# Will this change to a Trainium2 kernel pass its check?

The kernel runs 3 model parts in a row (loftr, wavlm, wan) on the 8 cores of one Trainium2 chip. It is written with Tile and Bass and kept as a source tree under src/, which a build step joins into one file. The check builds it, runs it in the instruction-level simulator with the race detector on, and compares the outputs with a reference. The source before the change passes.

## The change

~~~diff
--- a/src/common/vectors.py
+++ b/src/common/vectors.py
@@ -1,14 +1,17 @@
 from src.common.arena import Buf
 from src.common.types import BF16, F32
 from src.loftr.config import COLUMN_VECTORS as LOFTR
+from src.loftr.config import OWN_VECTORS
 from src.wan.config import COLUMN_VECTORS as WAN
 from src.wavlm.config import COLUMN_VECTORS as WAVLM
-BANKS = {"first": LOFTR, "later": WAVLM + WAN}
+BANKS = {"first": LOFTR, "own": OWN_VECTORS, "later": WAVLM + WAN}
 SIZES = {name: sum(e[1] for e in entries) for name, entries in BANKS.items()}
 BUFS = [
     Buf("vec.rows_first", (128,), BF16, "start", "start"),
+    Buf("vec.rows_own", (128,), BF16, "start", "start"),
     Buf("vec.rows_later", (128,), BF16, "start", "loftr.down"),
     Buf("vec.cols_first", (SIZES["first"],), F32, "start", "loftr.up"),
+    Buf("vec.cols_own", (SIZES["own"],), F32, "start", "loftr.up"),
     Buf("vec.cols_later", (SIZES["later"],), F32, "start", "wan.end"),
 ]
 class Vectors:
--- a/src/loftr/attention.py
+++ b/src/loftr/attention.py
@@ -56,60 +56,61 @@
         root = k.sbuf("loftr.root")[:, 0 : (hi - lo) * PART].rearrange("p (t m) -> p t m", m=PART)
         k.nc.scalar.activation(root, total, ACT.Ln, bias=k.consts.value(FLOOR))
         k.nc.scalar.activation(root, root, ACT.Exp, scale=-1.0)
-        out = self.mix[:].rearrange("p s (j t) -> p t (s j)", t=TILES)[:, lo:hi, :]
-        k.nc.vector.tensor_tensor(out, mix, root, ALU.mult)
+        out = self.mix[:].rearrange("p s (t j) -> p t s j", t=TILES)[:, lo:hi, :, :]
+        k.nc.vector.tensor_tensor(out, *(x.rearrange("p t (s j) -> p t s j", s=8) for x in (mix, root)), ALU.mult)
 def heads(k):
     q = Qkv(k)
-    dve, pool = k.nc.vector, k.nc.gpsimd
     q.moments(0)
     q.moments(1)
-    q.roots(0)
+    q.roots(0, 1)
+    k.vectors.turn("first")
+    q.moments(2)
+    q.roots(2)
+    q.scalar_moments(3)
+    q.normalize(0)
+    q.normalize(1)
+    q.turn(0)
+    q.moments(4)
+    q.roots(4)
+    q.columns(0)
+    q.normalize(2)
+    q.normalize(3)
+    q.normalize(4)
+    q.project(0, "k")
+    q.turn(1)
+    q.project(0, "qv")
     biases(k)
-    q.moments(2)
-    q.normalize(0, dve)
-    q.normalize(1, pool)
-    q.turn(0)
-    q.moments(3)
-    q.roots(1)
-    q.columns(0)
-    q.normalize(2, dve)
-    q.normalize(3, pool)
-    q.moments(4)
-    q.roots(2)
-    q.project(0)
-    q.turn(1)
     q.exponents(0, "k")
     q.exponents(0, "q")
-    q.normalize(4, dve)
     q.turn(2)
     q.store(0, "k")
     q.store(0, "q")
-    q.values(0)
     k.live["loftr.heads"] = q
 def attend(k):
     q, a = k.live["loftr.heads"], Attention(k)
     q.columns(1)
+    q.values(0)
     q.columns(2)
     a.key_rows(0)
     a.scores(0)
     q.project(1)
+    q.exponents(1, "k")
+    q.exponents(1, "q")
     a.states(0)
     q.project(2)
-    q.exponents(1, "k")
-    q.exponents(1, "q")
     q.store(1, "k")
     q.store(1, "q")
     q.values(1)
     a.values(0)
     a.key_rows(1)
     a.scores(1)
-    a.divide(0)
     q.exponents(2, "k")
     q.exponents(2, "q")
+    a.states(1)
+    a.divide(0)
     q.store(2, "k")
     q.store(2, "q")
     q.values(2)
-    a.states(1)
     a.values(1)
     a.scores(2)
     a.states(2)
--- a/src/loftr/config.py
+++ b/src/loftr/config.py
@@ -7,9 +7,10 @@
 EPS = 1e-5
 FLOOR = 1e-6
 COLUMN_VECTORS = (
-    ("loftr_g_a", 6, 128, None), ("loftr_b_a", 6, 128, None), ("loftr_b_q", 1, 128, own_heads), ("loftr_b_k", 1, 128, own_heads),
+    ("loftr_g_a", 6, 128, None), ("loftr_b_a", 6, 128, None),
     ("loftr_g_m", 6, 128, None), ("loftr_b_m", 6, 128, None), ("loftr_b_mup", 12, 128, None),
 )
+OWN_VECTORS = (("loftr_b_q", 1, 128, own_heads), ("loftr_b_k", 1, 128, own_heads))
 ROW_BIASES = ("b_o", "b_mdown")
 SHARDS = {}
 
--- a/src/loftr/load.py
+++ b/src/loftr/load.py
@@ -1,7 +1,7 @@
 from src.common.consts import causal_table
 from src.common.own import own_heads, own_tokens
 from src.common.stream import Load
-from src.common.types import PART
+from src.common.types import CHUNK, PART
 from src.loftr.config import ROW_BIASES, TILES
 LOADS = [
     *(Load(f"loftr.w_{name}", own=128) for name in "kqv"), Load("loftr.w_o"), Load("loftr.w_mup:0"), Load("loftr.w_mup:1"),
@@ -14,16 +14,17 @@
 def rows(k, batch):
     k.live["loftr.x"] = x = k.sbuf("loftr.x")
     for i in range(TILES):
-        batch.add(x, x[i::TILES, :], k.ins["loftr_x"][own_tokens(k.pids[batch.queue], i), :])
+        batch.add(x, x[CHUNK * i : CHUNK * i + CHUNK, :], k.ins["loftr_x"][own_tokens(k.pids[batch.queue], i), :])
 def small(k, batch):
     nc, t = k.nc, k.live
     t["loftr.rows"], t["loftr.causal"] = rows, mask = k.sbuf("loftr.rows"), k.sbuf("loftr.causal")
     nc.gpsimd.memset(rows[0:3, :], 0.0)
     for i, name in enumerate(ROW_BIASES):
         batch.add(rows, rows[i : i + 1, :], k.ins["loftr_" + name].rearrange("(o c) -> o c", o=1))
-    own = k.ins["loftr_b_v"].rearrange("(o c) -> o c", o=1)[:, own_heads(k.pids[batch.queue], 128)]
-    batch.add(rows, rows[2:3, 0:128], own)
     batch.add(mask, mask[:], nc.inline_tensor(causal_table(), name="loftr_causal")[:, :])
     t["loftr.v"] = v = k.sbuf("loftr.v")
     nc.gpsimd.memset(v[:], 1.0)
+def own(k, batch):
+    rows = k.live["loftr.rows"]
+    batch.add(rows, rows[2:3, 0:128], k.ins["loftr_b_v"].rearrange("(o c) -> o c", o=1)[:, own_heads(k.pids[batch.queue], 128)])
 
--- a/src/loftr/mlp.py
+++ b/src/loftr/mlp.py
@@ -1,4 +1,4 @@
-from src.common.exchange import ROWS, SLOTS
+from src.common.exchange import SLOTS
 from src.common.linear import accumulate, row_bias
 from src.common.norm import layer_stats, normalize
 from src.common.transpose import columns_with_gain, rows_to_columns
@@ -54,10 +54,10 @@
         for i in range(3):
             at = slice(384 * n + i * 128, 384 * n + (i + 1) * 128)
             nc.tensor.transpose(ps[:, i, :], y[:, at], k.consts.ident[0:TOKENS, 0:TOKENS])
-        of_block, out = (x.rearrange("p k (j t) -> p k j t", j=16) for x in (ps[:], yT[:, 3 * n : 3 * n + 3, :]))
-        nc.vector.tensor_copy(out, of_block[:, :, :, 0:4])
+        of_block = ps[:].rearrange("p k (t j) -> p k j t", j=16)[:, :, :, 0:4]
+        nc.vector.tensor_copy(yT[:, 3 * n : 3 * n + 3, :].rearrange("p k (j t) -> p k j t", j=16), of_block)
     k.exchange.send(0, SLOTS, yT[:].rearrange("p k t -> p (k t)"))
-    k.exchange.send(1, ROWS, y[:], sizes=dict(t=5, j=16))
+    k.exchange.send(1, dict(repeat="R (t j) c -> S (R j) t c"), y[:], sizes=dict(t=5, j=16))
     k.exchange.close()
 def output(k):
     k.nc.sync.dma_start(out=k.outs[0].rearrange("(t p) c -> p t c", p=128), in_=k.live["loftr.y_all"][:])
--- a/src/loftr/plan.py
+++ b/src/loftr/plan.py
@@ -12,6 +12,7 @@
     Buf("loftr.causal", (128,), BF16, "start", "loftr.attn"),
     Buf("loftr.x_all", (D,), BF16, "start", "loftr.attn", bufs=TILES),
     Buf("loftr.x", (D,), BF16, "start", "loftr.out", rows=TOKENS),
+    Buf("loftr.junk", (D,), BF16, "loftr.qkv", "loftr.qkv"),
     Buf("loftr.hT", (6, TILES * PART), BF16, "loftr.qkv", "loftr.attn"),
     Buf("loftr.e", (256,), F32, "loftr.qkv", "loftr.attn", bufs=4),
     Buf("loftr.qT", (TILES * PART,), BF16, "loftr.qkv", "loftr.attn"),
--- a/src/loftr/qkv.py
+++ b/src/loftr/qkv.py
@@ -20,13 +20,23 @@
         for n in range(2):
             nc.vector.bn_stats(raw[:, n, :], self.x[i][:, D // 2 * n : D // 2 * (n + 1)])
         nc.vector.bn_aggr(self.stat[g][0][:, i % 2, :], raw[:])
-    def roots(self, g):
-        n = GROUPS[g][1] - GROUPS[g][0]
-        mv, rstd = self.stat[g]
-        inverse_root(self.k, rstd[:, 0:n], mv[:, 0:n, 1], EPS)
-    def normalize(self, i, engine):
+    def roots(self, *tiles):
+        mv, rstd = self.stat[tiles[0] // 2]
+        at = slice(tiles[0] % 2, tiles[-1] % 2 + 1)
+        inverse_root(self.k, rstd[:, at], mv[:, at, 1], EPS)
+    def scalar_moments(self, i):
+        k, nc, x, junk = self.k, self.k.nc, self.x[i][:], self.k.sbuf("loftr.junk")
         mv, rstd = self.stat[i // 2]
-        normalize(self.k, self.x[i][:], self.x[i][:], mv[:, i % 2, 0:1], rstd[:, i % 2 : i % 2 + 1], engine)
+        mean, root = mv[:, i % 2, 0:1], rstd[:, i % 2 : i % 2 + 1]
+        sums, minus = k.small("loftr_sums", [128, 2]), k.small("loftr_minus", [128, 1])
+        nc.scalar.activation(junk[:], x, ACT.Copy, accum_out=sums[:, 0:1])
+        nc.scalar.activation(minus[:], sums[:, 0:1], ACT.Copy, scale=-1.0 / D)
+        nc.scalar.activation(mean, sums[:, 0:1], ACT.Copy, scale=1.0 / D)
+        nc.scalar.activation(junk[:], x, ACT.Square, bias=minus[:], accum_out=sums[:, 1:2])
+        inverse_root(k, root, sums[:, 1:2], EPS, 1.0 / D)
+    def normalize(self, i):
+        mv, rstd = self.stat[i // 2]
+        normalize(self.k, self.x[i][:], self.x[i][:], mv[:, i % 2, 0:1], rstd[:, i % 2 : i % 2 + 1])
     def turn(self, g):
         k, (lo, hi) = self.k, GROUPS[g]
         self.banks[g] = banks = [k.psum([128, 3, (hi - lo) * PART], BF16) for _ in range(2)]
@@ -44,17 +54,19 @@
                     nc.vector.tensor_scalar(out, bank[:, n, :], gain[:, at], bias[:, at], op0=ALU.mult, op1=ALU.add)
                 else:
                     nc.scalar.activation(out, bank[:, n, :], ACT.Identity, bias=bias[:, at], scale=gain[:, at])
-    def project(self, g):
+    def project(self, g, names="kqv"):
         k, nc, t, (lo, hi) = self.k, self.k.nc, self.k.live, GROUPS[g]
-        if hi - lo == 1:
-            bank = k.psum([128, 3, PART])
-            views = bank[:, 0, :], bank[:, 1, :], bank[:, 2:3, :]
-        else:
-            views = k.psum([128, (hi - lo) * PART])[:], k.psum([128, (hi - lo) * PART])[:], k.psum([128, hi - lo, PART])[:]
-        self.ps |= {(g, name): view for name, view in zip("kqv", views)}
-        for name in "kq":
-            accumulate(nc, self.ps[g, name], [(t["loftr.w_" + name][:, f, :], self.hT[:, f, span(g)]) for f in range(6)])
-        for i in range(lo, hi):
+        if "k" in names:
+            if hi - lo == 1:
+                bank = k.psum([128, 3, PART])
+                views = bank[:, 0, :], bank[:, 1, :], bank[:, 2:3, :]
+            else:
+                views = k.psum([128, (hi - lo) * PART])[:], k.psum([128, (hi - lo) * PART])[:], k.psum([128, hi - lo, PART])[:]
+            self.ps |= {(g, name): view for name, view in zip("kqv", views)}
+        for name in names:
+            if name != "v":
+                accumulate(nc, self.ps[g, name], [(t["loftr.w_" + name][:, f, :], self.hT[:, f, span(g)]) for f in range(6)])
+        for i in range(lo, hi) if "v" in names else ():
             pairs = [(self.hT[:, f, i * PART : (i + 1) * PART], t["loftr.w_v"][:, f, :]) for f in range(6)]
             accumulate(nc, self.ps[g, "v"][:, i - lo, :], [row_bias(k, t["loftr.rows"], 3, 2, 0, 128, PART), *pairs])
     def exponents(self, g, name):
@@ -69,7 +81,7 @@
         out = self.k.live["loftr.v"][:, GROUPS[g][0] : GROUPS[g][1], :, 0:64]
         self.k.nc.scalar.copy(out, self.ps.pop((g, "v")).rearrange("p t (h c) -> p t h c", h=2))
 def biases(k):
-    k.vectors.turn("first")
+    k.vectors.turn("own")
     one = k.small("loftr_b1", [128, 2])
     k.live["loftr.b1"] = [one[:, 0:1], one[:, 1:2]]
     for n, name in enumerate("kq"):
--- a/src/schedule.py
+++ b/src/schedule.py
@@ -15,9 +15,9 @@
 LOGS, EXPS, GELU = "natural_log_exp_and_others", "exp_and_others", "gelu_apprx_tanh_and_others"
 WORK = {
     "start": (
-        loftr_load.tokens, batch("first", "scalar", ident, vectors_of("first"), loftr_load.small),
-        tables(LOGS), load("loftr.w_k", "loftr.w_q", "loftr.w_v"), batch("rows", "sync", loftr_load.rows),
-        load("loftr.w_o", "loftr.w_mup:0", "loftr.w_mup:1"),
+        loftr_load.tokens, tables(LOGS), batch("first", "scalar", ident, vectors_of("first"), loftr_load.small),
+        load("loftr.w_k"), batch("own", "sync", vectors_of("own"), loftr_load.own), load("loftr.w_q", "loftr.w_v", "loftr.w_o"),
+        batch("rows", "sync", loftr_load.rows), load("loftr.w_mup:0", "loftr.w_mup:1"),
         batch("later", "sync", vectors_of("later"), wavlm_load.small, other_tables, wan_load.small, wavlm_load.positions),
         opened("loftr.mix"), fill(4),
     ),
--- a/src/wavlm/out.py
+++ b/src/wavlm/out.py
@@ -8,7 +8,7 @@
     k.live["wavlm.x"] = x = k.sbuf("wavlm.x")
     for h, _ in halves.HALVES:
         for t in range(4):
-            k.nc.sync.dma_start(out=x[64 * h + t : 64 * h + 64 : 4, :], in_=k.live["loftr.y"][t::5, HALF * h : HALF * (h + 1)])
+            k.nc.sync.dma_start(out=x[64 * h + t : 64 * h + 64 : 4, :], in_=k.live["loftr.y"][16 * t : 16 * t + 16, HALF * h : HALF * (h + 1)])
 def out_projection(k):
     nc, t = k.nc, k.live
     t["wavlm.z"], t["wavlm.xn"] = z, xn = k.sbuf("wavlm.z"), k.sbuf("wavlm.xn")
~~~

## Review

The change reorders the token rows, splits a vector bank and adds a scalar-engine moments path. How does the unchanged qkv.py allocate its statistics, PSUM banks and roots before the change?

~~~text
$ cat -n src/loftr/qkv.py | sed -n '1,76p'
1	from src.common.linear import accumulate, row_bias
2	from src.common.norm import inverse_root, normalize
3	from src.common.types import ACT, ALU, BF16, PART
4	from src.loftr.config import D, EPS
5	GROUPS = ((0, 2), (2, 4), (4, 5))
6	def span(g):
7	    lo, hi = GROUPS[g]
8	    return slice(lo * PART, hi * PART)
9	class Qkv:
10	    def __init__(self, k):
11	        t = k.live
12	        self.k, self.x, self.hT = k, t["loftr.x_all"], k.sbuf("loftr.hT")
13	        t["loftr.qT"], t["loftr.kT"] = k.sbuf("loftr.qT"), k.sbuf("loftr.kT")
14	        self.stat, self.banks, self.ps, self.e = {}, {}, {}, {}
15	    def moments(self, i):
16	        k, nc, g = self.k, self.k.nc, i // 2
17	        if i % 2 == 0:
18	            self.stat[g] = k.small("loftr_mv", [128, 2, nc.vector.BN_AGGR_DIM]), k.small("loftr_rstd", [128, 2])
19	        raw = k.small("loftr_raw", [128, 2, nc.vector.BN_STATS_DIM])
20	        for n in range(2):
21	            nc.vector.bn_stats(raw[:, n, :], self.x[i][:, D // 2 * n : D // 2 * (n + 1)])
22	        nc.vector.bn_aggr(self.stat[g][0][:, i % 2, :], raw[:])
23	    def roots(self, g):
24	        n = GROUPS[g][1] - GROUPS[g][0]
25	        mv, rstd = self.stat[g]
26	        inverse_root(self.k, rstd[:, 0:n], mv[:, 0:n, 1], EPS)
27	    def normalize(self, i, engine):
28	        mv, rstd = self.stat[i // 2]
29	        normalize(self.k, self.x[i][:], self.x[i][:], mv[:, i % 2, 0:1], rstd[:, i % 2 : i % 2 + 1], engine)
30	    def turn(self, g):
31	        k, (lo, hi) = self.k, GROUPS[g]
32	        self.banks[g] = banks = [k.psum([128, 3, (hi - lo) * PART], BF16) for _ in range(2)]
33	        for i in range(lo, hi):
34	            at = slice((i - lo) * PART, (i - lo + 1) * PART)
35	            for f in range(6):
36	                k.nc.tensor.transpose(banks[f // 3][:, f % 3, at], self.x[i][:, f * 128 : (f + 1) * 128], k.consts.ident)
37	    def columns(self, g):
38	        k, nc = self.k, self.k.nc
39	        gain, bias = k.vectors["loftr_g_a"], k.vectors["loftr_b_a"]
40	        for b, bank in enumerate(self.banks.pop(g)):
41	            for n in range(3):
42	                at, out = slice(3 * b + n, 3 * b + n + 1), self.hT[:, 3 * b + n, span(g)]
43	                if b == 1:
44	                    nc.vector.tensor_scalar(out, bank[:, n, :], gain[:, at], bias[:, at], op0=ALU.mult, op1=ALU.add)
45	                else:
46	                    nc.scalar.activation(out, bank[:, n, :], ACT.Identity, bias=bias[:, at], scale=gain[:, at])
47	    def project(self, g):
48	        k, nc, t, (lo, hi) = self.k, self.k.nc, self.k.live, GROUPS[g]
49	        if hi - lo == 1:
50	            bank = k.psum([128, 3, PART])
51	            views = bank[:, 0, :], bank[:, 1, :], bank[:, 2:3, :]
52	        else:
53	            views = k.psum([128, (hi - lo) * PART])[:], k.psum([128, (hi - lo) * PART])[:], k.psum([128, hi - lo, PART])[:]
54	        self.ps |= {(g, name): view for name, view in zip("kqv", views)}
55	        for name in "kq":
56	            accumulate(nc, self.ps[g, name], [(t["loftr.w_" + name][:, f, :], self.hT[:, f, span(g)]) for f in range(6)])
57	        for i in range(lo, hi):
58	            pairs = [(self.hT[:, f, i * PART : (i + 1) * PART], t["loftr.w_v"][:, f, :]) for f in range(6)]
59	            accumulate(nc, self.ps[g, "v"][:, i - lo, :], [row_bias(k, t["loftr.rows"], 3, 2, 0, 128, PART), *pairs])
60	    def exponents(self, g, name):
61	        nc, ps = self.k.nc, self.ps[g, name]
62	        self.e[g, name] = e = self.k.sbuf("loftr.e")[:, 0 : ps.shape[1]]
63	        nc.vector.tensor_scalar(e, ps, self.k.vectors["loftr_b_" + name], 0.0, op0=ALU.add, op1=ALU.min)
64	        nc.scalar.activation(e, e, ACT.Exp)
65	    def store(self, g, name):
66	        out, one = self.k.live[f"loftr.{name}T"][:, span(g)], self.k.live["loftr.b1"]["kq".index(name)]
67	        self.k.nc.vector.scalar_tensor_tensor(out, self.ps.pop((g, name)), one, self.e.pop((g, name)), op0=ALU.add, op1=ALU.max)
68	    def values(self, g):
69	        out = self.k.live["loftr.v"][:, GROUPS[g][0] : GROUPS[g][1], :, 0:64]
70	        self.k.nc.scalar.copy(out, self.ps.pop((g, "v")).rearrange("p t (h c) -> p t h c", h=2))
71	def biases(k):
72	    k.vectors.turn("first")
73	    one = k.small("loftr_b1", [128, 2])
74	    k.live["loftr.b1"] = [one[:, 0:1], one[:, 1:2]]
75	    for n, name in enumerate("kq"):
76	        k.nc.vector.tensor_scalar_add(one[:, n : n + 1], k.vectors["loftr_b_" + name], 1.0)
~~~

How does Vectors.turn use the row and column buffers, and which names does it look up?

~~~text
$ cat -n src/common/vectors.py | sed -n '1,43p'
1	from src.common.arena import Buf
2	from src.common.types import BF16, F32
3	from src.loftr.config import COLUMN_VECTORS as LOFTR
4	from src.wan.config import COLUMN_VECTORS as WAN
5	from src.wavlm.config import COLUMN_VECTORS as WAVLM
6	BANKS = {"first": LOFTR, "later": WAVLM + WAN}
7	SIZES = {name: sum(e[1] for e in entries) for name, entries in BANKS.items()}
8	BUFS = [
9	    Buf("vec.rows_first", (128,), BF16, "start", "start"),
10	    Buf("vec.rows_later", (128,), BF16, "start", "loftr.down"),
11	    Buf("vec.cols_first", (SIZES["first"],), F32, "start", "loftr.up"),
12	    Buf("vec.cols_later", (SIZES["later"],), F32, "start", "wan.end"),
13	]
14	class Vectors:
15	    def __init__(self, k):
16	        self.k, self.at, self.banks = k, {}, {}
17	    def add(self, bank, batch):
18	        k = self.k
19	        self.banks[bank] = rows, cols = k.sbuf("vec.rows_" + bank), k.sbuf("vec.cols_" + bank)
20	        k.nc.vector.memset(rows[:], 0.0)
21	        at = 0
22	        for name, n, width, own in BANKS[bank]:
23	            src = k.ins[name]
24	            if len(src.shape) == 2:
25	                src = src.rearrange("o c -> (o c)")
26	            src = src.rearrange("(r p) -> r p", p=width)
27	            if own:
28	                src = src[own(k.pids[batch.queue], n), :]
29	            batch.add(rows, rows[at : at + n, 0:width], src)
30	            while name in self.at:
31	                name += "+"
32	            self.at[name] = (cols, at, n)
33	            at += n
34	    def turn(self, bank):
35	        nc, (rows, cols) = self.k.nc, self.banks.pop(bank)
36	        ps = self.k.psum([128, 128], BF16)
37	        nc.tensor.transpose(ps[:], rows[:], self.k.consts.ident)
38	        nc.vector.tensor_copy(cols[:], ps[:, 0 : SIZES[bank]])
39	    def tile(self, name):
40	        return self.at[name][0]
41	    def __getitem__(self, name):
42	        cols, at, n = self.at[name]
43	        return cols[:, at : at + n]
~~~

vectors.py showed that turn reads the row tile, takes one PSUM tile and writes the column tile, and that rows_first has the lifetime start to start although heads calls turn. How do arena.py stages decide the addresses and the overlap of such tiles?

~~~text
$ cat -n src/common/arena.py | sed -n '1,58p'
1	import re
2	from dataclasses import dataclass
3	from src.common.stages import at
4	from src.common.types import F32, PART
5	SBUF_BYTES = 209_000
6	BANK = 2048
7	@dataclass(frozen=True)
8	class Buf:
9	    name: str
10	    shape: tuple
11	    dtype: object
12	    first: str
13	    last: str
14	    bufs: int = 1
15	    rows: int = PART
16	    @property
17	    def bytes(self):
18	        n = 4 if self.dtype == F32 else 2
19	        for d in self.shape:
20	            n *= d
21	        return -(-n // 32) * 32
22	    def meets(self, other):
23	        return at(self.first) <= at(other.last) and at(other.first) <= at(self.last)
24	def place(bufs):
25	    placed = []
26	    for b in sorted(bufs, key=lambda b: (-b.bytes * b.bufs, b.name)):
27	        size, low = b.bytes * b.bufs, 0
28	        for start, end, _ in sorted((s, e, o.name) for s, e, o in placed if b.meets(o)):
29	            if start - low >= size:
30	                break
31	            low = max(low, end)
32	        placed.append((low, low + size, b))
33	    top = max(e for _, e, _ in placed)
34	    assert top <= SBUF_BYTES, f"the plan needs {top} bytes of a partition"
35	    return {b.name: s for s, _, b in placed}, top
36	class Live(dict):
37	    def __init__(self, bufs):
38	        super().__init__()
39	        self.bufs, self.stage = bufs, "start"
40	    def __getitem__(self, name):
41	        b = self.bufs.get(name)
42	        assert b is None or at(b.first) <= at(self.stage) <= at(b.last), f"{name} in {self.stage}: planned for {b.first} ... {b.last}"
43	        return super().__getitem__(name)
44	class Arena:
45	    def __init__(self, tc, pool, psum, bufs):
46	        self.tc, self.pool, self.banks = tc, pool, psum
47	        self.bufs = {b.name: b for b in bufs}
48	        assert len(self.bufs) == len(bufs), "two buffers of one name"
49	        self.offsets, self.top = place(bufs)
50	        self.live = Live(self.bufs)
51	    def sbuf(self, name, rows=None):
52	        b = self.bufs[name]
53	        assert at(b.first) <= at(self.live.stage) <= at(b.last), f"{name} taken in {self.live.stage}: planned for {b.first} ... {b.last}"
54	        shape = [rows or b.rows, *b.shape]
55	        return self.pool.tile(shape, b.dtype, name=re.sub(r"\W", "_", name), tag=name, bufs=b.bufs, offset=self.offsets[name])
56	    def psum(self, shape, dtype=F32, kind="one"):
57	        return self.banks.tile(shape, dtype, name="ps_" + kind, tag=kind, **KINDS[kind])
58	KINDS = {"one": dict(offset=0, bufs=7), "warm": dict(offset=7 * BANK, bufs=1)}
~~~

The change showed a reordered start list in schedule.py. Which full list of stages and work items stands in the unchanged schedule.py?

~~~text
$ cat -n src/schedule.py | sed -n '1,80p'
1	from concourse import mybir
2	from src.common import consts, vectors, warm
3	from src.common.kernel import Kernel
4	from src.common.stages import STAGES
5	from src.common.steps import batch, close, fill, ident, load, opened, other_tables, step, tables, turn_vectors, vectors_of
6	from src.loftr import attention, load as loftr_load, mlp, plan as loftr_plan
7	from src.wan import attention as wan_attention, cross, enter, fold, load as wan_load, memory, mlp as wan_mlp, mod
8	from src.wan import out as wan_out, plan as wan_plan, qkv as wan_qkv, rope
9	from src.wavlm import attention as wavlm_attention, load as wavlm_load, mlp as wavlm_mlp, out as wavlm_out
10	from src.wavlm import plan as wavlm_plan, qkv as wavlm_qkv
11	PLAN = [*consts.BUFS, *warm.BUFS, *vectors.BUFS, *loftr_plan.BUFS, *wavlm_plan.BUFS, *wan_plan.BUFS]
12	LOADS = [*loftr_load.LOADS, *wavlm_load.LOADS, *wan_load.LOADS]
13	EXCHANGES = {**loftr_plan.EXCHANGES, **wavlm_plan.EXCHANGES, **wan_plan.EXCHANGES}
14	ORDERED = {getattr(mybir.EngineType, e) for e in ("SP", "PE", "DVE", "Activation")}
15	LOGS, EXPS, GELU = "natural_log_exp_and_others", "exp_and_others", "gelu_apprx_tanh_and_others"
16	WORK = {
17	    "start": (
18	        loftr_load.tokens, batch("first", "scalar", ident, vectors_of("first"), loftr_load.small),
19	        tables(LOGS), load("loftr.w_k", "loftr.w_q", "loftr.w_v"), batch("rows", "sync", loftr_load.rows),
20	        load("loftr.w_o", "loftr.w_mup:0", "loftr.w_mup:1"),
21	        batch("later", "sync", vectors_of("later"), wavlm_load.small, other_tables, wan_load.small, wavlm_load.positions),
22	        opened("loftr.mix"), fill(4),
23	    ),
24	    "loftr.qkv": (attention.heads,),
25	    "loftr.attn": (
26	        attention.attend, load("loftr.w_mdown:0", "loftr.w_mdown:1", "wavlm.w_q", "wavlm.w_k", "wavlm.w_v"),
27	        opened("loftr.y"), fill(2),
28	    ),
29	    "loftr.out": (mlp.out_projection, fill(1)),
30	    "loftr.up": (tables(GELU), mlp.up),
31	    "loftr.down": (mlp.down, tables(LOGS), opened("wavlm.mix"), turn_vectors, rope.tables, fill(1.5)),
32	    "wavlm.qkv": (load("wavlm.w_o", "wavlm.w_up", "wavlm.w_down", "wan.w_mod/a"), wavlm_out.load_residual, batch("gains", "sync", wavlm_load.gains), load("wan.w_ck"), wavlm_qkv.qkv),
33	    "wavlm.attn": (
34	        wavlm_attention.attend,
35	        opened("wavlm.h2"), fill(3),
36	    ),
37	    "wavlm.out": (wavlm_out.out_projection,),
38	    "wavlm.gather": (
39	        wavlm_out.gather_rows, close, batch("memory", "sync", wan_load.memory, gate="wavlm.h2"), load("wan.w_k", "wan.w_q", "wan.w_v"), mlp.output, opened("wavlm.parts"),
40	        wavlm_out.residual_rows, tables(EXPS), mod.silu, step(mod.modulation, "a"), tables(GELU), fill(4),
41	    ),
42	    "wavlm.mlp": (wavlm_mlp.mlp, step(mod.send, "a", 1), close, opened("wan.x"), tables(LOGS)),
43	    "wan.mod": (load("wan.w_mod/b"), memory.columns, memory.keys),
44	    "wan.memory": (),
45	    "wavlm.reduce": (wavlm_mlp.reduce, fill(0.5)),
46	    "wavlm.end": (),
47	    "wan.x": (fold.round_bias, step(mod.gain, 1), enter.enter, load("wan.w_o:0", "wan.w_o:1"), opened("wan.stats")),
48	    "wan.values": (fold.biases, step(fold.weights, "k"), step(fold.weights, "q"), step(mod.modulation, "b")),
49	    "wan.qk": (
50	        wan_qkv.rows_copy, step(fold.weights, "v"), step(wan_qkv.project, "k"), step(rope.send_stats, "stat_k", "cstat"), step(mod.send, "b", 2), close,
51	        opened("wan.stats_q", "b"), step(wan_qkv.project, "q"), step(rope.send_stats, "stat_q"), close, opened("wan.mix"),
52	        load("wan.w_cv", "wan.w_cq:0", "wan.w_cq:1"), enter.residual,
53	    ),
54	    "wan.v": (
55	        step(wan_qkv.values, (0,)), step(rope.turn, "q", 0), step(rope.turn, "q", 1), step(rope.turn, "k", 0), step(rope.turn, "k", 1),
56	        step(wan_qkv.values, (1,)), rope.key_scale, step(rope.scale_key, 0), step(rope.scale_key, 1), step(wan_qkv.values, (2,)),
57	    ),
58	    "wan.rope": (rope.query_scale,),
59	    "wan.attn": (wan_attention.attend, memory.scale_keys, memory.values),
60	    "wan.gates": (memory.send, close, load("wan.w_co:0", "wan.w_co:1", "wan.w_up", "wan.w_down"), opened("wan.h2"), mod.gates, step(mod.gain, 4)),
61	    "wan.out": (wan_out.out_projection, fill(1)),
62	    "wan.queries": (cross.queries, wan_out.out_residual, fill(1)),
63	    "wan.cross": (cross.cross,),
64	    "wan.crossout": (wan_out.cross_out, fill(0.5)),
65	    "wan.gather": (wan_out.gather_rows, enter.send_output, close, opened("wan.parts"), tables(GELU), fill(4)),
66	    "wan.up": (wavlm_mlp.output, wan_mlp.up),
67	    "wan.down": (step(wan_mlp.down, 0), close, opened("wan.parts_y", "b"), step(wan_mlp.down, 1)),
68	    "wan.reduce": (
69	        step(wan_mlp.reduce, 0, 1), close, opened("wan.y"), fill(3), step(wan_mlp.reduce, 1, 0), close,
70	        step(wan_mlp.output, 0),
71	    ),
72	    "wan.end": (step(wan_mlp.output, 1),),
73	}
74	def run(tc, ins, outs):
75	    with (
76	        tc.sbuf_pool(name="arena", bufs=1) as pool,
77	        tc.sbuf_pool(name="scratch", bufs=2) as scratch,
78	        tc.psum_pool(name="banks", bufs=1) as psum,
79	        tc.manual_schedule(engines=ORDERED),
80	    ):
~~~

arena.py showed a seven-slot PSUM tag; hazards so far are tiles placed over rows_own, cyclic PSUM waits, shared loftr.rows completions and token order. Which sizes and lifetimes does src/loftr/plan.py give?

~~~text
$ cat -n src/loftr/plan.py | sed -n '1,35p'
1	from src.common.arena import Buf
2	from src.common.types import BF16, F32, PART
3	from src.loftr.config import D, HIDDEN, TILES, TOKENS
4	BUFS = [
5	    *(Buf(f"loftr.w_{name}", (6, 128), BF16, "start", "loftr.attn") for name in "qkv"),
6	    Buf("loftr.w_o", (6, D), BF16, "start", "loftr.out"),
7	    Buf("loftr.w_mup:0", (3, HIDDEN), BF16, "start", "loftr.up"),
8	    Buf("loftr.w_mup:1", (3, HIDDEN), BF16, "start", "loftr.up"),
9	    Buf("loftr.w_mdown:0", (6, D), BF16, "loftr.attn", "loftr.down"),
10	    Buf("loftr.w_mdown:1", (6, D), BF16, "loftr.attn", "loftr.down"),
11	    Buf("loftr.rows", (D,), BF16, "start", "loftr.down"),
12	    Buf("loftr.causal", (128,), BF16, "start", "loftr.attn"),
13	    Buf("loftr.x_all", (D,), BF16, "start", "loftr.attn", bufs=TILES),
14	    Buf("loftr.x", (D,), BF16, "start", "loftr.out", rows=TOKENS),
15	    Buf("loftr.hT", (6, TILES * PART), BF16, "loftr.qkv", "loftr.attn"),
16	    Buf("loftr.e", (256,), F32, "loftr.qkv", "loftr.attn", bufs=4),
17	    Buf("loftr.qT", (TILES * PART,), BF16, "loftr.qkv", "loftr.attn"),
18	    Buf("loftr.kT", (TILES * PART,), BF16, "loftr.qkv", "loftr.attn"),
19	    Buf("loftr.v", (TILES, 2, 65), BF16, "start", "loftr.attn"),
20	    Buf("loftr.k_rows", (4, 128), BF16, "loftr.qkv", "loftr.attn"),
21	    Buf("loftr.s", (2, TILES, 128), BF16, "loftr.qkv", "loftr.attn"),
22	    Buf("loftr.state", (2, 65), BF16, "loftr.qkv", "loftr.attn", bufs=2),
23	    Buf("loftr.root", (256,), F32, "loftr.qkv", "loftr.attn", bufs=2),
24	    Buf("loftr.mix", (8, TOKENS), BF16, "loftr.attn", "loftr.up"),
25	    Buf("loftr.mix_in", (8, TOKENS), BF16, "start", "loftr.out"),
26	    Buf("loftr.x2", (D,), F32, "loftr.out", "loftr.down", rows=TOKENS),
27	    Buf("loftr.x2n", (D,), BF16, "loftr.out", "loftr.up", rows=TOKENS),
28	    Buf("loftr.h2T", (6, TOKENS), BF16, "loftr.up", "loftr.up"),
29	    Buf("loftr.zh", (6, TOKENS), F32, "loftr.up", "loftr.up", bufs=2),
30	    Buf("loftr.hid", (12, TOKENS), BF16, "loftr.up", "loftr.down"),
31	    Buf("loftr.y", (D,), BF16, "loftr.down", "wavlm.attn", rows=TOKENS),
32	    Buf("loftr.yT", (6, 64), BF16, "loftr.down", "wavlm.attn"),
33	    Buf("loftr.y_all", (TILES, D), BF16, "loftr.qkv", "wavlm.gather"),
34	]
35	EXCHANGES = {"loftr.mix": ("loftr.mix_in",), "loftr.y": ("wavlm.hT", "loftr.y_all")}
~~~

The loftr entries alone do not fix the addresses, because arena.py places the buffers of every plan by size and lifetime. Which buffers does src/wan/plan.py add to that placement?

~~~text
$ cat -n src/wan/plan.py | sed -n '1,80p'
1	from src.common.arena import Buf
2	from src.common.types import BF16, F32
3	from src.wan.config import D, HALF, HIDDEN, HTILES, MEMORY, TILES, TOKENS
4	WEIGHTS = [
5	    Buf("wan.w_mod/b", (TILES, 768), BF16, "wavlm.mlp", "wan.attn"),
6	    Buf("wan.w_mod/a", (TILES, 384), BF16, "wavlm.qkv", "wavlm.gather"),
7	    Buf("wan.w_ck", (TILES, 256), BF16, "wavlm.qkv", "wan.values"),
8	    Buf("wan.w_cv", (TILES, 256), BF16, "wavlm.gather", "wan.attn"),
9	    Buf("wan.w_q", (TILES, 256), BF16, "wavlm.attn", "wan.values"),
10	    Buf("wan.w_k", (TILES, 256), BF16, "wavlm.attn", "wan.values"),
11	    Buf("wan.w_v", (TILES, 256), BF16, "wavlm.gather", "wan.v"),
12	    Buf("wan.w_o:0", (6, D), BF16, "wan.mod", "wan.out"),
13	    Buf("wan.w_o:1", (6, D), BF16, "wan.x", "wan.out"),
14	    Buf("wan.w_cq:0", (6, D), BF16, "wan.qk", "wan.queries"),
15	    Buf("wan.w_cq:1", (6, D), BF16, "wan.qk", "wan.queries"),
16	    Buf("wan.w_co:0", (6, D), BF16, "wan.gates", "wan.crossout"),
17	    Buf("wan.w_co:1", (6, D), BF16, "wan.gates", "wan.crossout"),
18	    Buf("wan.w_up", (TILES, HIDDEN), BF16, "wan.gates", "wan.up"),
19	    Buf("wan.w_down", (HTILES, D), BF16, "wan.gates", "wan.down"),
20	]
21	EARLY = [
22	    Buf("wan.rows", (D,), BF16, "start", "wan.reduce"),
23	    Buf("wan.cos_in", (4, 64), BF16, "start", "loftr.down"),
24	    Buf("wan.sin_in", (4, 64), BF16, "start", "loftr.down"),
25	    Buf("wan.twice", (4, 64, 2), BF16, "start", "loftr.down", bufs=2),
26	    Buf("wan.cosT", (512,), BF16, "loftr.qkv", "wan.rope"),
27	    Buf("wan.sinT", (512,), BF16, "loftr.qkv", "wan.rope"),
28	    Buf("wan.mem", (2, D), BF16, "wavlm.qkv", "wan.values"),
29	    Buf("wan.memT", (TILES, MEMORY), BF16, "wavlm.attn", "wan.attn"),
30	    Buf("wan.silu", (TILES,), BF16, "wavlm.attn", "wan.values"),
31	    Buf("wan.mod_own/b", (6,), F32, "wan.values", "wan.queries"),
32	    Buf("wan.mod/b", (48,), F32, "wan.x", "wan.reduce"),
33	    Buf("wan.mod_own/a", (3,), F32, "wavlm.attn", "wan.mod"),
34	    Buf("wan.mod/a", (24,), F32, "wavlm.attn", "wan.reduce"),
35	    Buf("wan.gate2", (HALF,), F32, "wan.gates", "wan.out"),
36	    Buf("wan.gate5", (HALF,), F32, "wan.gates", "wan.reduce"),
37	    Buf("wan.ck", (2, MEMORY), BF16, "wavlm.gather", "wan.crossout"),
38	    Buf("wan.cv", (2, 256), BF16, "wan.memory", "wan.crossout"),
39	    Buf("wan.csq", (2, MEMORY), BF16, "wavlm.gather", "wan.values"),
40	    Buf("wan.cstat", (MEMORY,), F32, "wavlm.gather", "wan.attn"),
41	    Buf("wan.cstat_all", (MEMORY,), F32, "wavlm.mlp", "wan.attn"),
42	    Buf("wan.crk", (MEMORY,), F32, "wan.v", "wan.attn"),
43	    Buf("wan.ck_all", (8, 2, MEMORY), BF16, "wan.x", "wan.cross"),
44	    Buf("wan.cv_all", (8, 2, 256), BF16, "wan.x", "wan.cross"),
45	]
46	SELF = [
47	    Buf("wan.w_qf", (6, 256), BF16, "wavlm.mlp", "wan.qk"),
48	    Buf("wan.w_kf", (6, 256), BF16, "wavlm.mlp", "wan.qk"),
49	    Buf("wan.w_vf", (6, 256), BF16, "wavlm.mlp", "wan.attn"),
50	    Buf("wan.foldtmp", (256,), F32, "wavlm.mlp", "wan.v", bufs=3),
51	    Buf("wan.fold_b", (4,), F32, "wan.mod", "wan.qk"),
52	    Buf("wan.fold_v", (256,), BF16, "wan.mod", "wan.attn"),
53	    Buf("wan.b_v", (256,), BF16, "start", "wan.values"),
54	    Buf("wan.xn", (384,), BF16, "wan.x", "wan.x"),
55	    Buf("wan.x", (3, 128), BF16, "wan.x", "wan.v"),
56	    Buf("wan.xT", (8, 6 * TOKENS), BF16, "wavlm.mlp", "wan.v"),
57	    Buf("wan.xTv", (6, 512), BF16, "wan.qk", "wan.attn"),
58	    Buf("wan.sq", (2, 512), BF16, "wan.qk", "wan.qk", bufs=2),
59	    Buf("wan.qg", (2, 512), BF16, "wan.qk", "wan.v"),
60	    Buf("wan.kg", (2, 512), BF16, "wan.qk", "wan.v"),
61	    Buf("wan.v", (4, 256), BF16, "wan.v", "wan.attn"),
62	    Buf("wan.stat_q", (512,), F32, "wan.qk", "wan.attn"),
63	    Buf("wan.stat_k", (512,), F32, "wan.qk", "wan.attn"),
64	    Buf("wan.stat_q_all", (512,), F32, "wan.x", "wan.rope"),
65	    Buf("wan.stat_k_all", (512,), F32, "wan.x", "wan.rope"),
66	    Buf("wan.rk", (512,), F32, "wan.v", "wan.v"),
67	    Buf("wan.rq", (4,), F32, "wan.rope", "wan.attn"),
68	    Buf("wan.t1", (512,), BF16, "wan.v", "wan.v", bufs=2),
69	    Buf("wan.t2", (512,), BF16, "wan.v", "wan.v", bufs=2),
70	    Buf("wan.qT", (2, 512), BF16, "wan.v", "wan.attn"),
71	    Buf("wan.kT", (2, 512), BF16, "wan.v", "wan.attn"),
72	    Buf("wan.p", (1, 512), BF16, "wan.attn", "wan.attn", bufs=3),
73	    Buf("wan.pT", (4, 512), BF16, "wan.attn", "wan.attn", bufs=2),
74	    Buf("wan.mix", (8, 2, TOKENS), BF16, "wan.attn", "wan.queries"),
75	    Buf("wan.mix_all", (16, TOKENS), BF16, "wan.qk", "wan.out"),
76	]
77	CROSS = [
78	    Buf("wan.res", (HALF,), BF16, "wan.qk", "wan.queries"),
79	    Buf("wan.x2", (HALF,), F32, "wan.out", "wan.crossout"),
80	    Buf("wan.x2b", (HALF,), BF16, "wan.out", "wan.queries"),
~~~

The placement also depends on the wavlm buffers that live in the first stages. Which buffers does src/wavlm/plan.py list, with what sizes and lifetimes?

~~~text
$ cat -n src/wavlm/plan.py | sed -n '1,41p'
1	from src.common.arena import Buf
2	from src.common.types import BF16, F32
3	from src.wavlm.config import D, HALF, HIDDEN, TOKENS
4	BUFS = [
5	    Buf("wavlm.w_q", (6, 128), BF16, "start", "wavlm.qkv"),
6	    Buf("wavlm.w_k", (6, 128), BF16, "start", "wavlm.qkv"),
7	    Buf("wavlm.w_v", (6, 128), BF16, "start", "wavlm.qkv"),
8	    Buf("wavlm.w_o", (6, D), BF16, "loftr.qkv", "wavlm.out"),
9	    Buf("wavlm.w_up", (6, HIDDEN), BF16, "wavlm.qkv", "wavlm.mlp"),
10	    Buf("wavlm.w_down", (3, D), BF16, "wavlm.qkv", "wavlm.mlp"),
11	    Buf("wavlm.rows", (D,), BF16, "start", "wavlm.reduce"),
12	    Buf("wavlm.gains", (4, HALF), BF16, "loftr.qkv", "wavlm.end"),
13	    Buf("wavlm.pos", (2, 2, 256), BF16, "start", "wavlm.attn"),
14	    Buf("wavlm.x", (HALF,), BF16, "wavlm.qkv", "wavlm.out"),
15	    Buf("wavlm.hT", (8, 6 * TOKENS), BF16, "loftr.qkv", "wavlm.qkv"),
16	    Buf("wavlm.hTv", (6, 512), BF16, "wavlm.qkv", "wavlm.qkv"),
17	    Buf("wavlm.qT", (512,), BF16, "wavlm.qkv", "wavlm.attn"),
18	    Buf("wavlm.kp", (2, 512), BF16, "start", "wavlm.attn"),
19	    Buf("wavlm.v", (4, 128), BF16, "wavlm.qkv", "wavlm.attn"),
20	    Buf("wavlm.p", (1, 256), BF16, "wavlm.attn", "wavlm.attn", bufs=4),
21	    Buf("wavlm.pT", (2, 2, 128), BF16, "wavlm.attn", "wavlm.attn", bufs=4),
22	    Buf("wavlm.mix", (8, TOKENS), BF16, "wavlm.attn", "wavlm.gather"),
23	    Buf("wavlm.mix_all", (8, TOKENS), BF16, "loftr.down", "wavlm.out"),
24	    Buf("wavlm.z", (HALF,), F32, "wavlm.out", "wavlm.gather"),
25	    Buf("wavlm.xn", (HALF,), BF16, "wavlm.out", "wavlm.gather"),
26	    Buf("wavlm.x1", (HALF,), F32, "wavlm.gather", "wavlm.reduce"),
27	    Buf("wavlm.t", (3, 2, TOKENS), BF16, "wavlm.gather", "wavlm.gather"),
28	    Buf("wavlm.h2", (3, 2, TOKENS), BF16, "wavlm.gather", "wan.mod"),
29	    Buf("wavlm.h2T", (8, 6 * TOKENS), BF16, "wavlm.attn", "wavlm.mlp"),
30	    Buf("wavlm.hid", (3, 512), BF16, "wavlm.mlp", "wavlm.mlp"),
31	    Buf("wavlm.part", (4, D), BF16, "wavlm.mlp", "wavlm.end"),
32	    Buf("wavlm.parts", (4, D), BF16, "wavlm.gather", "wavlm.reduce"),
33	    Buf("wavlm.z2", (HALF,), F32, "wavlm.reduce", "wavlm.end"),
34	    Buf("wavlm.y", (HALF,), BF16, "wavlm.reduce", "wan.up"),
35	    Buf("wavlm.y_all", (4, D), BF16, "wan.gates", "wan.up"),
36	]
37	EXCHANGES = {
38	    "wavlm.mix": ("wavlm.mix_all",),
39	    "wavlm.h2": ("wavlm.h2T",),
40	    "wavlm.parts": ("wavlm.parts", "wan.mod/a"),
41	}
~~~

wan/plan.py prints shapes in named constants, and the address sums still lack the warm buffers, the stage order and the vector tables. What do these lines in src/ print for them?

~~~text
$ grep -rnE '^D, |^TOKENS|^TILES|^TOKENS, TILES|HIDDEN.*= |^PART|CHUNK.*= |CORES.*= |STAGES = |STAGES\b.*\(|^def at|index\(|warm\.|Buf\("warm|\("wavlm_[a-z_]+", [0-9]|\("wan_[a-z_]+", [0-9]|\.index|WORK' src
src/wan/cross.py:52:        k.warm.fill(NS)
src/wan/config.py:2:D, HALF = 1536, 768
src/wan/config.py:3:TILES = 12
src/wan/config.py:5:TOKENS = 64
src/wan/config.py:7:HIDDEN, HTILE, HTILES = 560, 112, 5
src/wan/config.py:12:    ("wan_cond", 12, 128, None), ("wan_b_mod", 3, 128, own_rows(0)), ("wan_b_mod", 6, 128, own_rows(24)),
src/wan/config.py:13:    ("wan_b_q", 2, 128, own_heads), ("wan_b_k", 2, 128, own_heads),
src/wan/config.py:14:    ("wan_g_qn", 2, 128, own_heads), ("wan_g_kn", 2, 128, own_heads),
src/wan/config.py:15:    ("wan_g_cqn", 12, 128, None), ("wan_g_ckn", 12, 128, None),
src/wan/config.py:16:    ("wan_b_ck", 2, 128, own_heads), ("wan_b_up", 5, 112, None),
src/wan/mlp.py:42:    y, rows, row, parts = k.sbuf("wan.y"), t["wan.rows"], ROW_BIASES.index("b_down"), t[f"wan.parts_{half}"]
src/wan/mod.py:5:PARTS = {"a": (3, "wan_b_mod"), "b": (6, "wan_b_mod+")}
src/wan/attention.py:28:        values(k, (3,)) if u == 0 else k.warm.fill(2 * NS)
src/wan/attention.py:40:def attend(k):
src/wan/qkv.py:11:    xT, n = by_feature(t["wan.xT"], 6), 2 * "qk".index(name)
src/wan/out.py:15:        self.k, self.w, self.row = k, [k.live[f"wan.w_{name}:{i}"] for i in range(2)], ROW_BIASES.index("b_" + name)
src/wavlm/config.py:2:D, HALF = 768, 384
src/wavlm/config.py:4:TOKENS = 64
src/wavlm/config.py:5:HIDDEN = 384
src/wavlm/config.py:10:    ("wavlm_b_q", 1, 128, own_heads), ("wavlm_b_k", 1, 128, own_heads),
src/wavlm/config.py:11:    ("wavlm_g_a", 6, 128, None), ("wavlm_b_a", 6, 128, None), ("wavlm_b_up", 3, 128, None),
src/wavlm/attention.py:28:        k.warm.fill(NS)
src/wavlm/attention.py:50:def attend(k):
src/schedule.py:11:PLAN = [*consts.BUFS, *warm.BUFS, *vectors.BUFS, *loftr_plan.BUFS, *wavlm_plan.BUFS, *wan_plan.BUFS]
src/schedule.py:16:WORK = {
src/schedule.py:85:                for work in WORK[stage]:
src/common/stages.py:1:STAGES = (
src/common/stages.py:7:def at(stage):
src/common/stages.py:8:    return STAGES.index(stage)
src/common/warm.py:3:BUFS = [Buf("warm", (512,), BF16, "start", "wan.end")]
src/common/consts.py:24:        fold[p, t, 4 * (p % CHUNK) + t] = 1
src/common/consts.py:56:        return self.values[:, VALUES.index(v) : VALUES.index(v) + 1]
src/common/steps.py:6:    return lambda k: k.warm.fill(int(us * 1000))
src/common/own.py:3:HEAD_CORES = 6
src/common/types.py:7:CORES = 8
src/common/types.py:8:PART = 128
src/common/types.py:9:CHUNK = 16
src/loftr/config.py:4:TILES = 5
src/loftr/config.py:5:TOKENS = 80
src/loftr/config.py:6:HIDDEN = 1536
(44 lines in all)
~~~

The meaning of a late release under Tile's manual schedule is not shown by src/. Which lines of docs/ describe deadlock and releases?

~~~text
$ grep -rnE '[Dd]eadlock|manual_schedule|[Oo]verlap|release' docs
(library or docs, not printed)
~~~

The constants are D 768, TILES 5, TOKENS 80 and CHUNK 16. The docs search pointed to docs/trainium-docs/programming-models/02-tile.md lines 48 and 62 on hand-placed tiles. What exactly does a first write onto shared bytes wait for?

~~~text
$ cat -n docs/trainium-docs/programming-models/02-tile.md | sed -n '32,105p'
(library or docs, not printed)
~~~

arena.py line 23 compares stage indices that src/common/stages.py lines 1 to 8 hold. In which order do the stages stand?

~~~text
$ cat -n src/common/stages.py | sed -n '1,8p'
1	STAGES = (
2	    "start", "loftr.qkv", "loftr.attn", "loftr.out", "loftr.up", "loftr.down",
3	    "wavlm.qkv", "wavlm.attn", "wavlm.out", "wavlm.gather", "wavlm.mlp", "wan.mod", "wan.memory",
4	    "wavlm.reduce", "wavlm.end", "wan.x", "wan.values", "wan.qk", "wan.v", "wan.rope", "wan.attn", "wan.gates",
5	    "wan.out", "wan.queries", "wan.cross", "wan.crossout", "wan.gather", "wan.up", "wan.down", "wan.reduce", "wan.end",
6	)
7	def at(stage):
8	    return STAGES.index(stage)
~~~

For tiles placed with offset=, 02-tile.md line 48 makes a tile's first write wait for the last use of earlier written tiles that share its bytes; lines 184 to 206 concern the written engine order. In arena.py, stages.py and plan order, loftr.junk and vec.rows_own both fit below byte 18432. Does that page call such an order a deadlock?

~~~text
$ cat -n docs/trainium-docs/programming-models/02-tile.md | sed -n '180,212p'
(library or docs, not printed)
~~~

vectors.py lines 17 to 20 take and write rows_own in start, and schedule.py lines 14 and 79 fix the written order on PE, DVE and Activation. Will loftr.junk, on the bytes of rows_own, be written before the last read of rows_own can issue?

## Verdict

1. The change adds loftr.junk (768 x 2 = 1536 bytes, loftr.qkv to loftr.qkv) and vec.rows_own (256 bytes, start to start).
2. Placement: arena.py line 23 lets both overlap. loftr.w_mdown:0 and :1 (6 x 768 x 2 = 9216 each, from loftr.attn) go before the loftr.w_mup halves, so they take 0 to 18432 and push up every start or loftr.qkv buffer that reaches loftr.attn. Junk, rows_first and rows_own do not meet them. Junk gets 0-1536, rows_first 0-256, rows_own 256-512.
3. Before, no junk existed, and biases turned rows_first ahead of turn(0). Now turn("first") still precedes the junk, but biases (turn("own")) stands after project(0,"qv").
4. Tile makes the junk's first write, the Copy on ACT in scalar_moments(3), wait for the last use of rows_own, the PE transpose in turn("own"). schedule.py line 14 keeps PE and ACT in written order. That transpose stands behind project(0,"k"), which reads hT from columns(0); its ACT half stands behind the junk Copy. ACT waits for PE and PE for ACT: a cycle.
5. PSUM: the second bank of turn(2) is allocation 11 of heads on a tag of seven slots, so it needs a slot that an earlier allocation gave back; even group 0's k, last read by store(0,"k") on DVE, does not need turn(2), so this likely passes.
6. Token order: mix, x, y and load_residual agree on 16t+j. The two completions of loftr.rows remain open, weighed lower.

Forecast: deadlock.

## The check

~~~text
tile_stack_loftr_wavlm_wan.py: 47 modules, 1870 lines
E   concourse.bass_interp.DeadlockException: Deadlock detected!
E   Tile loftr_junk_298 (needed by I-301, InstActivation from src/loftr/qkv.py:32) is waiting for a slot of tag 'loftr.junk' of pool 'arena' (bufs=1); live tiles on the bytes of that tag's free slots: vec_rows_own_157.
E   If tiles on the same bytes must be live at the same time, give one of them other bytes, for example with offset= or a larger ring window.
Core 0 deadlocked waiting for tile slot loftr_junk_298 (space=SB, bytes=196608, tag=Some("loftr.junk_arena_95")) in I-301
(cores stuck: [0]; every core's waits and its program are in check.log)
1 failed
~~~

## Finding the cause

I-301, an InstActivation from src/loftr/qkv.py line 32, waits for the loftr.junk slot while vec_rows_own_157 is live on its bytes. Which other waits does check.log print for the stuck engines, and from which lines?

~~~text
$ grep -rnE 'waiting for|waits for|qkv.py:3[0-9]|vectors.py:3[0-9]|rows_own|is stuck|blocked' check.log
2:Core 0, ins I-302, InstActivation from src/loftr/qkv.py:33 deadlocked waiting for instruction I-301, InstActivation from src/loftr/qkv.py:32 to complete in instruction I-302
3:Core 0, ins I-303, InstActivation from src/loftr/qkv.py:34 deadlocked waiting for instruction I-301, InstActivation from src/loftr/qkv.py:32 to complete in instruction I-303
4:Core 0, ins I-303, InstActivation from src/loftr/qkv.py:34 deadlocked waiting for instruction I-302, InstActivation from src/loftr/qkv.py:33 to start in instruction I-303
5:Core 0, ins I-304, InstActivation from src/loftr/qkv.py:35 deadlocked waiting for instruction I-302, InstActivation from src/loftr/qkv.py:33 to complete in instruction I-304
6:Core 0, ins I-304, InstActivation from src/loftr/qkv.py:35 deadlocked waiting for instruction I-301, InstActivation from src/loftr/qkv.py:32 to complete in instruction I-304
7:Core 0, ins I-304, InstActivation from src/loftr/qkv.py:35 deadlocked waiting for instruction I-303, InstActivation from src/loftr/qkv.py:34 to start in instruction I-304
8:Core 0, ins I-305, InstActivation from src/common/norm.py:4 deadlocked waiting for instruction I-304, InstActivation from src/loftr/qkv.py:35 to complete in instruction I-305
9:Core 0, ins I-306, InstActivation from src/common/norm.py:5 deadlocked waiting for instruction I-305, InstActivation from src/common/norm.py:4 to complete in instruction I-306
10:Core 0, ins I-329, InstActivation from src/common/norm.py:4 deadlocked waiting for instruction I-306, InstActivation from src/common/norm.py:5 to start in instruction I-329
11:Core 0, ins I-330, InstActivation from src/common/norm.py:5 deadlocked waiting for instruction I-329, InstActivation from src/common/norm.py:4 to complete in instruction I-330
12:Core 0, ins I-331, InstActivation from src/loftr/qkv.py:56 deadlocked waiting for instruction I-330, InstActivation from src/common/norm.py:5 to start in instruction I-331
13:Core 0, ins I-332, InstActivation from src/loftr/qkv.py:56 deadlocked waiting for instruction I-331, InstActivation from src/loftr/qkv.py:56 to start in instruction I-332
14:Core 0, ins I-333, InstActivation from src/loftr/qkv.py:56 deadlocked waiting for instruction I-332, InstActivation from src/loftr/qkv.py:56 to start in instruction I-333
15:Core 0, ins I-333, InstActivation from src/loftr/qkv.py:56 deadlocked waiting for instruction I-331, InstActivation from src/loftr/qkv.py:56 to start in instruction I-333
16:Core 0, ins I-338, InstTensorScalarPtr from src/common/norm.py:19 deadlocked waiting for instruction I-306, InstActivation from src/common/norm.py:5 to complete in instruction I-338
17:Core 0, ins I-338, InstTensorScalarPtr from src/common/norm.py:19 deadlocked waiting for instruction I-304, InstActivation from src/loftr/qkv.py:35 to complete in instruction I-338
[cut]
~~~

The bytes of rows_own follow from the Buf line that ends its life in start. Which lines of the changed src/ name rows_own, rows_first, loftr.junk or turn a bank, so that the last use and the lifetime can be compared?

~~~text
$ grep -rnE 'rows_own|rows_first|loftr\.junk|vectors\.turn\(|biases\(k\)' src
src/wan/fold.py:15:def biases(k):
src/common/steps.py:27:    k.vectors.turn("later")
src/common/vectors.py:10:    Buf("vec.rows_first", (128,), BF16, "start", "start"),
src/common/vectors.py:11:    Buf("vec.rows_own", (128,), BF16, "start", "start"),
src/loftr/plan.py:15:    Buf("loftr.junk", (D,), BF16, "loftr.qkv", "loftr.qkv"),
src/loftr/attention.py:66:    k.vectors.turn("first")
src/loftr/attention.py:82:    biases(k)
src/loftr/qkv.py:28:        k, nc, x, junk = self.k, self.k.nc, self.x[i][:], self.k.sbuf("loftr.junk")
src/loftr/qkv.py:83:def biases(k):
src/loftr/qkv.py:84:    k.vectors.turn("own")
~~~

The two lookups showed the ACT chain from I-301 through src/loftr/qkv.py line 56, the PE matmuls of src/common/linear.py line 4 and the transposes of src/loftr/qkv.py line 46 stuck behind it, and the Buf of rows_own ending in start. Does a lifetime through loftr.qkv give rows_own bytes apart from loftr.junk and let the build finish?

The message names loftr.junk, needed by I-301, the ACT Copy at src/loftr/qkv.py line 32, while vec_rows_own is live on its bytes. The change's Buf for vec.rows_own at src/common/vectors.py line 11 ends its life in start, but turn("own") reads it in loftr.qkv, from biases at src/loftr/attention.py line 82. The change's loftr.junk lives in loftr.qkv, so src/common/arena.py line 23 lets both share bytes. On ACT, columns(0) (src/loftr/qkv.py line 56) follows I-301. On PE, the matmuls of project(0,"k") (src/common/linear.py line 4) wait for columns(0), and the transposes of turn(1) and then that of rows_own stand behind them. That last transpose would free the bytes for I-301, so the circle closes.

~~~diff
--- a/src/common/vectors.py
+++ b/src/common/vectors.py
@@ -8,7 +8,7 @@
 SIZES = {name: sum(e[1] for e in entries) for name, entries in BANKS.items()}
 BUFS = [
     Buf("vec.rows_first", (128,), BF16, "start", "start"),
-    Buf("vec.rows_own", (128,), BF16, "start", "start"),
+    Buf("vec.rows_own", (128,), BF16, "start", "loftr.qkv"),
     Buf("vec.rows_later", (128,), BF16, "start", "loftr.down"),
     Buf("vec.cols_first", (SIZES["first"],), F32, "start", "loftr.up"),
     Buf("vec.cols_own", (SIZES["own"],), F32, "start", "loftr.up"),
~~~

The arena keeps vec.rows_own off the bytes of loftr.junk, so I-301 should no longer wait for a later PE transpose and the build should finish. The check then likely passes, with the late slot release in turn(2) and the two completions of loftr.rows as the remaining risks.

~~~text
tile_stack_loftr_wavlm_wan.py: 47 modules, 1870 lines
Relative error of output 0 in the simulator: 3.005e-03
Relative error of output 1 in the simulator: 8.285e-03
Relative error of output 2 in the simulator: 7.938e-03
1 passed
~~~

## Why

The change ended vec.rows_own's lifetime in start, although turn("own") transposes it in loftr.qkv, so the arena let loftr.junk lie on its bytes. Tile's scheduler stopped the build: the first Copy of scalar_moments(3), on ACT, waited for those bytes. On ACT, columns(0) came after that Copy; on PE, project(0,"k") needed columns(0), and the transpose that would free rows_own came later still. Extending the lifetime to loftr.qkv, the one line edited, made the check pass, which bears out the shared bytes; no run tried turning rows_own earlier.

In these runs, rows_first, planned to end in start, held with its transpose written ahead of loftr.qkv's other PE work; rows_own, planned alike, failed with its transpose behind project(0) and loftr.junk on its bytes, and held once planned through loftr.qkv.

Read before the verdict: src/loftr/qkv.py:1-76, src/common/vectors.py:1-43, src/common/arena.py:1-58, src/schedule.py:1-80, src/loftr/plan.py:1-35, src/wan/plan.py:1-80, src/wavlm/plan.py:1-41, docs/trainium-docs/programming-models/02-tile.md:32-105, src/common/stages.py:1-8, docs/trainium-docs/programming-models/02-tile.md:180-212.
